# Will this change to a Trainium2 kernel pass its check?

The kernel runs 3 model parts in a row (commandr, nemotron, minicpmd) on the 8 cores of one Trainium2 chip. It is written with Tile and Bass and kept as a source tree under src/, which a build step joins into one file. The check builds it, runs it in the instruction-level simulator with the race detector on, and compares the outputs with a reference. The source before the change passes.

## The change

~~~diff
--- a/src/commandr/layer.py
+++ b/src/commandr/layer.py
@@ -61,20 +61,29 @@
         own = b.yT[:, j, 0:NEXT]
         r.gather(x_next[:, j, :, :], own)
         norm.add(own)
+    def run(jobs):
+        for _, begin, end in jobs:
+            begin()
+            end()
     mine, everyone = norm.rows_buffers()
+    scatter = lambda j: r.scatter(b.recv[j % 2][:], b.part[j % 2][:])
     with Round(k, [t[:] for t in b.recv] + [x_next[:], everyone], 7) as r:
-        for j, jobs in enumerate(pieces):
-            for _, begin, end in jobs:
-                begin()
-                end()
-            if j:
-                finish(j - 1, r)
-            r.scatter(b.recv[j % 2][:], b.part[j % 2][:])
+        run(pieces[0])
+        scatter(0)
+        run(pieces[1])
+        scatter(1)
+        finish(0, r)
+        run(pieces[2][:4])
+        k.stream.hold()
+        run(pieces[2][4:])
+        scatter(2)
+        finish(1, r)
         filler.fill(4)
-        finish(NEXT_OWN - 1, r)
+        finish(2, r)
         norm.rows()
         r.gather_rows(everyone, mine)
         filler.fill(4)
+    k.stream.release(everyone.bitcast(BF)[0:1, 0:16])
 def last_piece(k, b):
     i = NEXT_OWN % 2
     with Round(k, [b.recv[i][:]], 1) as r:
--- a/src/nemotron/layer.py
+++ b/src/nemotron/layer.py
@@ -62,6 +62,7 @@
         k.nc.vector.tensor_copy(out=b.own1[:, j, :], in_=ps[:])
         norm.add(send[:, j, :])
     mine, everyone = norm.rows_buffers()
+    k.stream.hold()
     with Round(k, [t[:] for t in recv] + [b.x1[:], everyone], 7) as r:
         for j in range(OWN):
             mlp.project(k, b, j, (0, 1, 3), evac)
@@ -69,7 +70,6 @@
         fill(2)
         finish(0, r)
         last()
-        k.stream.hold()
         finish(1, r)
         fill(2)
         finish(2, r)
~~~

## Review

The diff reorders scatter and finish and adds a stream hold and release in src/commandr/layer.py, and moves a hold in src/nemotron/layer.py. What do the lines of src/commandr/layer.py around the changed Round show about pieces, buffers and fills?

~~~text
$ cat -n src/commandr/layer.py | sed -n '1,80p'
1	from src.commandr import attention, buffers, ffn, loads, norm, out, qkv, residual
2	from src.commandr.config import KT, NEXT, NEXT_OWN, OWN, TOKENS, TT
3	from src.common import handover, rope
4	from src.common.exchange import Round
5	from src.common.hw import BF, P
6	from src.common.vectors import Vectors
7	def spread(tile):
8	    pairs = tile.rearrange("t (a b) -> t a b", b=2)
9	    return [pairs[:, :, 0], pairs[:, :, 1]]
10	def start(k, prompt):
11	    b = buffers.make(k)
12	    b.vectors = Vectors(k, "c", {"gain": k.ins["commandr_g_a"]})
13	    k.stream.push(prompt)
14	    b.angles = rope.Angles(k, "c", {n: k.ins[f"commandr_{n}"] for n in ("cos", "sin")}, TOKENS, spread)
15	    return b
16	def project(k, b):
17	    prompt = [[k.stream[f"c.x{tt}.{i}"] for i in range(2)] for tt in range(TT)]
18	    norm.normalize(k, 0, prompt[0])
19	    b.gain = b.vectors.turn(4)["gain"]
20	    for tt, x in enumerate(prompt):
21	        proj = qkv.Projection(k, b, tt, ((0, 1), (2, 3))[tt % 2])
22	        flip = lambda i: norm.flip(k, tt, x, b.hT, b.gain, i, 6 + i // norm.STEP % 2)
23	        flip(0)
24	        flip(8)
25	        proj.step(0)
26	        flip(16)
27	        proj.step(8)
28	        flip(24)
29	        k.stream.free(*(f"c.x{tt}.{i}" for i in range(2)))
30	        if tt:
31	            qkv.rotate(k, b, tt - 1, (4, 5))
32	        if tt < TT - 1:
33	            norm.normalize(k, tt + 1, prompt[tt + 1])
34	        proj.step(16)
35	        if tt == 0:
36	            b.cos, b.sin = b.angles.turn(5)
37	        proj.step(24)
38	        proj.evacuate()
39	def feed(k, b, between):
40	    b.xcol = residual.load(k)
41	    chunks = ffn.steps(k, b, ((2, 3), (0, 1)))
42	    next(chunks)
43	    qkv.rotate(k, b, TT - 1, (4, 5))
44	    next(chunks)
45	    for _ in attention.steps(k, b):
46	        next(chunks)
47	    b.xT = k.arena.get("c.xT", [P, OWN, TOKENS], BF)
48	    residual.flip(k, b.xcol, b.xT, 4)
49	    between()
50	    for _ in chunks:
51	        pass
52	    buffers.make_out(k, b)
53	def add_up(k, b, j, banks):
54	    ps = handover.fold(k, banks[j % len(banks)], b.recv[j % 2], [b.xT[:, j, :]])
55	    k.nc.scalar.copy(out=b.yT[:, j, :], in_=ps[:])
56	def hand_over(k, b, x_next, norm, filler):
57	    pieces = [out.piece(k, b, j, (1, 2, 3)) for j in range(NEXT_OWN)]
58	    filler.add(out.piece(k, b, NEXT_OWN, (4, 5)))
59	    def finish(j, r):
60	        add_up(k, b, j, (6, 7))
61	        own = b.yT[:, j, 0:NEXT]
62	        r.gather(x_next[:, j, :, :], own)
63	        norm.add(own)
64	    mine, everyone = norm.rows_buffers()
65	    with Round(k, [t[:] for t in b.recv] + [x_next[:], everyone], 7) as r:
66	        for j, jobs in enumerate(pieces):
67	            for _, begin, end in jobs:
68	                begin()
69	                end()
70	            if j:
71	                finish(j - 1, r)
72	            r.scatter(b.recv[j % 2][:], b.part[j % 2][:])
73	        filler.fill(4)
74	        finish(NEXT_OWN - 1, r)
75	        norm.rows()
76	        r.gather_rows(everyone, mine)
77	        filler.fill(4)
78	def last_piece(k, b):
79	    i = NEXT_OWN % 2
80	    with Round(k, [b.recv[i][:]], 1) as r:
~~~

The diff names stream.hold and stream.release. Where in the whole of src are hold, release, and the stream's class defined and called?

~~~text
$ grep -rnE 'hold\(|release\(|class |held' src
src/nemotron/layer.py:72:        k.stream.hold()
src/nemotron/layer.py:79:    k.stream.release(everyone.bitcast(BF)[0:1, 0:16])
src/nemotron/layer.py:87:    k.stream.hold()
src/nemotron/layer.py:100:    k.stream.release(landing[0:1, 7, 0:16])
src/commandr/qkv.py:5:class Projection:
src/common/filler.py:1:class Filler:
src/common/arena.py:15:class Arena:
src/common/stream.py:2:class Load:
src/common/stream.py:19:class Stream:
src/common/stream.py:27:        self.held = False
src/common/stream.py:42:    def hold(self):
src/common/stream.py:43:        self.held = True
src/common/stream.py:44:    def release(self, arrival):
src/common/stream.py:45:        self.held = False
src/common/stream.py:54:        while self.queue and not self.held:
src/common/evac.py:1:class Evacuator:
src/common/consts.py:3:class Consts:
src/common/rope.py:7:class Angles:
src/common/vectors.py:2:class Vectors:
src/common/exchange.py:2:class Round:
src/common/norms.py:28:class ColumnNorm:
src/minicpmd/mix.py:29:    k.stream.release(recv[0:1, 7, 0:16])
src/minicpmd/layer.py:27:    k.stream.hold()
src/minicpmd/layer.py:34:    k.stream.release(b.recv[0:1, 7, 0:16])
src/minicpmd/attention.py:97:    k.stream.hold()
src/build.py:43:class Module:
src/build.py:112:            self.edit(n.lineno, line.index(n.name.encode(), line.index(b"class " if isinstance(n, ast.ClassDef) else b"def ", n.col_offset) + 4), n.name, self.prefix + n.name)
~~~

The source already has four calls of hold and four of release, each release with a tile passed to it. What do hold, release and the queue loop of src/common/stream.py do, and what if a load is wanted while held?

~~~text
$ cat -n src/common/stream.py | sed -n '1,80p'
1	from src.common.hw import BF, P, width
2	class Load:
3	    def __init__(self, name, shape, source=None, store=None, clear=None):
4	        self.name, self.shape, self.source = name, shape, source
5	        self.store = store
6	        self.clear = clear
7	    @property
8	    def bytes(self):
9	        n = width(BF)
10	        for s in self.shape[1:]:
11	            n *= s
12	        return n
13	LANES = 4
14	SMALL = 8
15	DESCRIPTOR = 512
16	def cap(out):
17	    dims = [n for n in out.shape[1:] if n > 1]
18	    return {"max_dma_last_dim": DESCRIPTOR} if len(dims) == 1 and dims[0] * width(BF) % DESCRIPTOR == 0 else {}
19	class Stream:
20	    def __init__(self, k, base, size):
21	        self.k, self.base, self.size = k, base, size
22	        self.head = 0
23	        self.queue = []
24	        self.live = {}
25	        self.sems = [k.tc.alloc_semaphore(f"load{i}") for i in range(LANES)]
26	        self.small = [k.tc.alloc_semaphore(f"small{i}") for i in range(SMALL)]
27	        self.held = False
28	        self.gate = k.arena.get("k.gate", [1, 16], BF)
29	    def start(self, tile, out, source, sems=None):
30	        sems = sems or self.small
31	        sem = sems.pop(0)
32	        sems.append(sem)
33	        with self.k.tc.tile_critical(name="load", done={(sem, 16): [tile[:]]}):
34	            self.k.nc.sync.dma_start(out=out, in_=source, **cap(out)).then_inc(sem, 16)
35	    def push(self, loads):
36	        self.queue += loads
37	        self.pump()
38	    def free(self, *names):
39	        for name in names:
40	            del self.live[name]
41	        self.pump()
42	    def hold(self):
43	        self.held = True
44	    def release(self, arrival):
45	        self.held = False
46	        self.k.nc.sync.dma_start(out=self.gate[:], in_=arrival)
47	        self.pump()
48	    def room(self, nbytes):
49	        at = self.head if self.head + nbytes <= self.size else 0
50	        if any(at < end and first < at + nbytes for first, end, _ in self.live.values()):
51	            return None
52	        return at
53	    def pump(self):
54	        while self.queue and not self.held:
55	            load = self.queue[0]
56	            nbytes = -(-load.bytes // 32) * 32
57	            at = self.room(nbytes)
58	            if at is None:
59	                return
60	            self.queue.pop(0)
61	            self.head = at + nbytes
62	            tile = self.k.arena.at(load.name, load.shape, BF, self.base + at)
63	            self.live[load.name] = (at, at + nbytes, tile)
64	            if load.clear:
65	                self.k.nc.gpsimd.memset(load.clear(tile), 0.0)
66	            if load.source is not None:
67	                self.start(tile, load.store(tile) if load.store else tile[:], load.source, self.sems)
68	    def __getitem__(self, name):
69	        assert name in self.live, f"{name} is not loaded; the ring holds {sorted(self.live)}"
70	        return self.live[name][2]
71	def rows_by_partition(ap, first, last):
72	    return ap.rearrange("(p k) m -> p k m", p=P)[:, first:last, :]
73	def rows_by_tile(ap, first, last):
74	    return ap[first * P : last * P, :].rearrange("(k p) m -> p k m", p=P)
~~~

The Round in hand_over uses scatter, gather and gather_rows. Which semaphores and counts does src/common/exchange.py use for these, and does it match arrivals to calls by order?

~~~text
$ cat -n src/common/exchange.py | sed -n '1,80p'
1	from src.common.hw import GROUP
2	class Round:
3	    def __init__(self, k, outs, sends):
4	        self.k, self.used = k, 0
5	        self.guard = k.tc.collective(replica_groups=GROUP, shared_outs=list(outs), sems=sends)
6	    def __enter__(self):
7	        self.cc = self.guard.__enter__()
8	        return self
9	    def __exit__(self, *error):
10	        assert error[0] or self.used == len(self.cc.sems)
11	        return self.guard.__exit__(*error)
12	    def _send(self, dst, src, **form):
13	        sem = self.cc.sems[self.used]
14	        self.used += 1
15	        inc = self.cc.remote_dma_broadcast_einops(dst, src, remote_sem=sem, **form)
16	        return self.cc.wait_inc(sem, inc, acquire=[dst])
17	    def gather(self, dst, src):
18	        return self._send(dst, src, repeat="R p f -> S p R f")
19	    def gather_rows(self, dst, src):
20	        return self._send(dst, src, repeat="R p f -> S (R p) f")
21	    def scatter(self, dst, src):
22	        return self._send(dst, src, rearrange="R p S f -> S p R f")
~~~

The commandr diff splits pieces[2] at 4 jobs. What jobs does out.piece in src/commandr/out.py return, and which loads does each take?

~~~text
$ cat -n src/commandr/out.py | sed -n '1,60p'
1	from src.commandr.config import COLS, FT, HEADS, TOKENS
2	from src.common import gemm
3	from src.common.evac import Evacuator
4	from src.common.hw import CORES, F32, P
5	TILE_US = 2.2
6	def operands(k, b, tile):
7	    c = tile * P // COLS * COLS
8	    o = tile * P - c
9	    w_o, w_down = k.stream[f"c.o.{c}"], k.stream[f"c.down.{c}"]
10	    pairs = [(w_o[:, g, o : o + P], b.mixT[:, g, :]) for g in range(HEADS)]
11	    return pairs + [(w_down[:, f, o : o + P], b.hidT[:, f, :]) for f in range(FT)]
12	def piece(k, b, j, banks):
13	    evac = Evacuator(k)
14	    part = b.part[j % 2]
15	    jobs = []
16	    for core in range(CORES):
17	        box, tile = [], j * CORES + core
18	        def start(core=core, tile=tile, box=box):
19	            ps = k.arena.bank("out", [P, TOKENS], F32, banks[core % len(banks)])
20	            gemm.accumulate(k, ps[:], operands(k, b, tile))
21	            box.append(ps)
22	            if (tile + 1) * P % COLS == 0:
23	                c = tile * P // COLS * COLS
24	                k.stream.free(f"c.o.{c}", f"c.down.{c}")
25	        jobs.append((TILE_US, start, lambda core=core, box=box: evac.copy(part[:, core, :], box[0][:])))
26	    return jobs
~~~

Round sends then calls wait_inc on the same semaphore. Scatter 2 writes recv[0] on peers again, so where in lib are collective, wait_inc and remote_dma_broadcast_einops defined?

~~~text
$ grep -rnE 'def wait_inc|def collective|def remote_dma_broadcast|shared_outs|acquire' lib/concourse
(library or docs, not printed)
~~~

A held stream raises an assertion if a load is not live, so the load order decides. Which loads does src/commandr/loads.py queue and in what sizes?

~~~text
$ cat -n src/commandr/loads.py | sed -n '1,60p'
1	from src.commandr.config import COLS, D, FF, HEADS, KT, OWN, TT
2	from src.common.hw import P
3	from src.common.stream import Load, rows_by_tile
4	QKV_STEP = 8
5	def prompt(k, tt):
6	    x = k.ins["commandr_x"][tt * P : (tt + 1) * P, :]
7	    return [Load(f"c.x{tt}.{i}", [P, D // 2], x[:, i * D // 2 : (i + 1) * D // 2]) for i in range(2)]
8	def qkv(k, i):
9	    out = []
10	    for part, cols in (("q", HEADS * P), ("k", P), ("v", P)):
11	        src = rows_by_tile(k.ins[f"commandr_w_{part}"], i, i + QKV_STEP)
12	        out.append(Load(f"c.{part}.{i}", [P, QKV_STEP, cols], src))
13	    return out
14	def start(k):
15	    groups = [qkv(k, i) for i in range(0, KT, QKV_STEP)]
16	    x = [prompt(k, tt) for tt in range(TT)]
17	    return x[0] + groups[0] + groups[1] + x[1] + groups[2] + groups[3] + x[2]
18	def ffn(k):
19	    out = []
20	    for c in range(0, FF, 2 * P):
21	        cols = min(2 * P, FF - c)
22	        for part in ("gate", "up"):
23	            src = k.ins[f"commandr_w_{part}"][:, c : c + cols]
24	            for i in (0, KT // 2):
25	                out.append(Load(f"c.{part}.{c // P}.{i}", [P, KT // 2, cols], rows_by_tile(src, i, i + KT // 2)))
26	    return out
27	def out(k, j):
28	    res = []
29	    for c in range(j * D // OWN, (j + 1) * D // OWN, COLS):
30	        for part in ("o", "down"):
31	            w = k.ins[f"commandr_w_{part}"]
32	            tiles = w.shape[0] // P
33	            res.append(Load(f"c.{part}.{c}", [P, tiles, COLS], rows_by_tile(w[:, c : c + COLS], 0, tiles)))
34	    return res
~~~

The loads are sized by names from the commandr config. What do the commandr config, the ring plan and its stages say?

~~~text
$ grep -rnE '"ring"|^(OWN|COLS|NEXT|NEXT_OWN|TOKENS|D|FF|FT|HEADS|KT|KB|LOW|TT|P|CORES)\b.* = |c\.(recv|part)' src
src/nemotron/config.py:3:TOKENS = 192
src/nemotron/config.py:4:TT = 2
src/nemotron/config.py:5:D = 3072
src/nemotron/config.py:6:KT = D // P
src/nemotron/config.py:7:OWN = KT // CORES
src/nemotron/config.py:8:HEADS = 3
src/nemotron/config.py:12:NEXT = 32
src/schedule.py:32:    k.root = tc.nc.sync.partition_id() < 1
src/schedule.py:34:    at, size, _, _ = k.arena.plan["ring"]
src/commandr/config.py:4:TOKENS = 384
src/commandr/config.py:5:TT = TOKENS // P
src/commandr/config.py:6:D = 4096
src/commandr/config.py:7:KT = D // P
src/commandr/config.py:8:HEADS = 4
src/commandr/config.py:10:FF = 7168 // CORES
src/commandr/config.py:11:FT = FF // P
src/commandr/config.py:12:NEXT = 192
src/commandr/config.py:13:OWN = 4
src/commandr/config.py:14:NEXT_OWN = 3
src/commandr/config.py:15:COLS = 512
src/commandr/buffers.py:24:    b.part = [get(f"c.part{i}", [P, CORES, TOKENS], BF) for i in range(2)]
src/commandr/buffers.py:25:    b.recv = [get(f"c.recv{i}", [P, CORES, TOKENS], BF) for i in range(2)]
src/common/plan.py:15:SHARED["ring"] = (RING * KB, (TOP - RING) * KB, "start", "end")
src/common/hw.py:7:P = 128
src/common/hw.py:8:CORES = 8
src/common/hw.py:9:KB = 1024
src/minicpmd/config.py:4:D = 2560
src/minicpmd/config.py:5:KT = D // P
src/minicpmd/config.py:6:HEADS = 40
src/minicpmd/config.py:15:FF = 6400 // CORES
src/minicpmd/config.py:16:FT = 7
src/shards.py:2:COLS = (None, EIGHT)
~~~

Commandr piece 2 is tiles 16 to 23 with COLS 512. src/common/plan.py line 15 gives the ring as (TOP - RING) KB. What are TOP and RING there?

~~~text
$ cat -n src/common/plan.py | sed -n '1,40p'
1	from src.common.hw import KB, P
2	CONST, LOW, RING, TOP = 0, 12, 86, 207
3	def pack(base, rows):
4	    out, at = {}, int(base * KB)
5	    for name, size, first, last in rows:
6	        out[name] = (at, size, first, last)
7	        at += -(-size // 32) * 32
8	    return out
9	SHARED = pack(
10	    CONST,
11	    [(f"k.{name}", 2 * P, "start", "end") for name in ("ident", "ones", "mask", "crot", "nrot", "mrot")]
12	    + [("k.columns", 32 * 4, "start", "end"), ("k.gate", 32, "start", "end")],
13	)
14	SHARED["k.ones32"] = (int(11.5 * KB), 4 * P, "start", "end")
15	SHARED["ring"] = (RING * KB, (TOP - RING) * KB, "start", "end")
~~~

Where in tile.py is wait_inc's text on the reuse of recv[0] by scatter 2?

~~~text
$ grep -rnE 'def wait_inc|block_collective|overwrit|every core|peer' lib/concourse/tile.py
(library or docs, not printed)
~~~

Plan.py puts the ring at 86 to 207 KB, so 121 KB. finish calls handover.fold on recv. Which engine reads recv in src/common/handover.py?

~~~text
$ cat -n src/common/handover.py | sed -n '1,40p'
1	from src.common.hw import CORES, F32, P
2	def fold(k, bank, recv, more=()):
3	    n = recv.shape[2]
4	    out = k.arena.bank("fold", [P, n], F32, bank)
5	    parts = [recv[:, r, :] for r in range(CORES)] + list(more)
6	    for i, part in enumerate(parts):
7	        k.nc.tensor.matmul(out[:], lhsT=k.consts.ident[:], rhs=part, start=i == 0, stop=i == len(parts) - 1)
8	    return out
~~~

fold reads recv on nc.tensor. The tile.py grep pointed to wait_inc at 727. Do its lines order a peer's second send behind the read?

~~~text
$ cat -n lib/concourse/tile.py | sed -n '727,806p'
(library or docs, not printed)
~~~

The docstring says that on a block's own semaphore a default wait_inc executes nothing, and that whatever this core afterwards reads from or writes to the buffers in acquire= waits for the arrivals. How the simulator reports cross-core races is open. Does the check on the changed kernel report the reuse of recv[0] by scatter 2 as unordered with a peer's fold of piece 0?

## Verdict

1. The change sends commandr scatter(1) before finish(0) and scatter(2) before finish(1), adds a hold and release there, and moves Nemotron's hold ahead of its Round.
2. Stream: loads.py and the 121 KB ring should place c.o/c.down.2560, 3072 and 3584 at 0-33 KB, free before the commandr hold. The hold likely finds what it uses; release pumps the rest.
3. The gate DMA reads everyone. Any wait cycle there is unlikely, not excluded.
4. part[0] is rewritten by piece 2 on the sending core, where Tile likely tracks the send's read.
5. recv[0] weighs most. scatter(2) writes peers' recv[0], which each peer's fold(0) reads by matmul (handover.py 7). Before, A sent scatter(2) after its gather(1), hence after fold(1), which needed B's scatter(1), sent behind B's gather(0) and fold(0).
6. Now B sends scatter(1) before fold(0). A's scatter(2) follows A's gather(0), which proves only that B sent scatter(0). The wait_inc marker of exchange.py 16 executes nothing on Pool (tile.py 745-746), so A does not wait for B's gather(0). Nothing orders A's write after B's read. The race detector likely reports it.

Forecast: data race.

## The check

~~~text
tile_stack_commandr_nemotron_minicpmd.py: 51 modules, 1956 lines
E   concourse.bass_interp.WorkerRaceCondition: Worker process crashed during simulation: 1 (exit code 1), 2 (exit code 1), 3 (exit code 1), 4 (exit code 1), 5 (exit code 1), 6 (exit code 1), 7 (exit code 1), 8 (exit code 1)
E   Worker 1 raised bass_rust.RaceCondition: Multi-core race on c_recv0_191_2118: prior op issued by core 0, current op issued by core 3 (detected on core 0)
E   WRITE(c_recv0_191_2118) without proper synchronization with prior op READ(c_recv0_191_2118) which is core 0 PE instruction #2782, but this WRITE is only synchronized with core 0 PE instructions through #2598.
E   Prior Instruction I-2390 :  PE Matmult out=[dt.float32@fold_223_2386_set:[[384, 128], [1, 384]]] in=[dt.bfloat16@c_recv0_191_2118_set+1152:[[3072, 128], [1, 384]], dt.bfloat16@k_ident_3_108_set:[[128, 128], [1, 128]]] start_tensor_calc=False stop_tensor_calc=False tile_size=(128, 128) tile_position=(0, 0) ldweights=False  layer=timed_kernel
E   Current Instruction I-2512 :  PL RemoteDMABroadcastHostgenTriggerAnt wait:S[Activation_88]>=94 out=[dt.bfloat16@c_recv0_191_2118_set:[[3072, 128], [1, 3072]]] in=[dt.bfloat16@c_part0_189_2116_set:[[3072, 128], [1, 3072]]] contiguous_bytes=768 remote_sem=116 remote_sem_name=collective_3_88 local_sem_update=SyncUpdate(sync_type='semaphore', id=133, ant_name='DMAHOSTGEN0_88', update_mode='sem-add-imm', update_value=16, update_reg=None) src_stride_d=768 src_stride_i=262144 src_stride_j=0 dst_stride_s=768 dst_stride_i=262144 dst_stride_j=0 dim_i=128 dim_j=1 dst_shared=False cce=0 cce_dtype=0 replica_group_size=8 port_peer_only=False  layer=timed_kernel
E   Prior READ AP: PhysicalAccessPattern(ap=[[3072, 128], [1, 384]], offset=1152, dtype=dt.bfloat16, dynamic_ap_info=None, memref='c_recv0_191_2118', memsetref='c_recv0_191_2118_set', shape_register=None, bass_ap=None)
E   Current WRITE AP: PhysicalAccessPattern(ap=[[3072, 128], [1, 384]], offset=1152, dtype=dt.bfloat16, dynamic_ap_info=None, memref='c_recv0_191_2118', memsetref='c_recv0_191_2118_set', shape_register=None, bass_ap=None)
E   Shadow view of prior READ:669
E   Shadow view of current WRITE:669
E   Prior Instruction Traceback:
E     File "test_sim_stack_commandr_nemotron_minicpmd.py", line 1161, in test_tile_stack_commandr_nemotron_minicpmd
E       _rtest()
E     File "test_sim_stack_commandr_nemotron_minicpmd.py", line 867, in test_tile_stack_commandr_nemotron_minicpmd
E       _ret = tile_stack_commandr_nemotron_minicpmd_kernel(tc, ins, outs)
E     File "src/main.py:5, in tile_stack_commandr_nemotron_minicpmd_kernel
E       schedule__run(tc, ins, outs)
E     File "src/schedule.py:68, in schedule__run
E       commandr_layer__hand_over(k, c, n.x0, norm, filler)
E     File "src/commandr/layer.py:75, in commandr_layer__hand_over
E       finish(0, r)
E     File "src/commandr/layer.py:60, in finish
E       commandr_layer__add_up(k, b, j, (6, 7))
E     File "src/commandr/layer.py:54, in commandr_layer__add_up
E       ps = common_handover__fold(k, banks[j % len(banks)], b.recv[j % 2], [b.xT[:, j, :]])
E     File "src/common/handover.py:7, in common_handover__fold
E       k.nc.tensor.matmul(out[:], lhsT=k.consts.ident[:], rhs=part, start=i == 0, stop=i == len(parts) - 1)
E   Current Instruction Traceback:
E     File "test_sim_stack_commandr_nemotron_minicpmd.py", line 1161, in test_tile_stack_commandr_nemotron_minicpmd
E       _rtest()
E     File "test_sim_stack_commandr_nemotron_minicpmd.py", line 867, in test_tile_stack_commandr_nemotron_minicpmd
E       _ret = tile_stack_commandr_nemotron_minicpmd_kernel(tc, ins, outs)
E     File "src/main.py:5, in tile_stack_commandr_nemotron_minicpmd_kernel
E       schedule__run(tc, ins, outs)
E     File "src/schedule.py:68, in schedule__run
E       commandr_layer__hand_over(k, c, n.x0, norm, filler)
E     File "src/commandr/layer.py:79, in commandr_layer__hand_over
E       scatter(2)
E     File "src/commandr/layer.py:69, in <lambda>
E       scatter = lambda j: r.scatter(b.recv[j % 2][:], b.part[j % 2][:])
E     File "src/common/exchange.py:22, in scatter
...
E       trigger = self.tc.nc.gpsimd.remote_dma_broadcast_einops(
E     File "concourse/bass.py", line 830, in remote_dma_broadcast_einops
E   (The other workers' errors are in this exception's `raised`, and on stderr.)
1 failed
~~~

## Finding the cause

The race is on recv0, a remote write against fold's read, as weighed. A wait that Pool executes on gather 0 before scatter 2 would order it. What else runs on gpsimd in src that such a wait would delay?

~~~text
$ grep -rnE 'gpsimd|block_collective|\.gather\(|_send\(' src
src/nemotron/layer.py:61:        r.gather(b.x1[:, j, :, :], send[:, j, :])
src/nemotron/layer.py:98:        r.gather(landing, b.next[:].rearrange("p j t -> p (j t)"))
src/nemotron/layer.py:102:    k.nc.gpsimd.tensor_copy(out=b.yT[:, :, 0:NEXT], in_=b.next[:])
src/nemotron/write.py:16:    k.nc.gpsimd.memset(b.ynat[:, TT - 1, :, :], 0.0)
src/schedule.py:56:        k.pid = k.nc.gpsimd.partition_id()
src/commandr/layer.py:62:        r.gather(x_next[:, j, :, :], own)
src/commandr/residual.py:9:        k.nc.gpsimd.dma_start(out=out[:, tt, :, :], in_=x[:, :, bass.ds(k.pid * P, P)])
src/common/stream.py:65:                self.k.nc.gpsimd.memset(load.clear(tile), 0.0)
src/common/consts.py:13:        self.k.nc.gpsimd.memset(self.ones[:], 1.0)
src/common/consts.py:15:        self.k.nc.gpsimd.memset(self.ones32[:], 1.0)
src/common/consts.py:21:            self.k.nc.gpsimd.memset(self.columns[value], value)
src/common/consts.py:27:        k.nc.gpsimd.memset(out[:], 0.0)
src/common/consts.py:29:            k.nc.gpsimd.affine_select(
src/common/consts.py:37:        k.nc.gpsimd.memset(out[:], 0.0)
src/common/consts.py:38:        k.nc.gpsimd.affine_select(
src/common/rope.py:25:                self.k.nc.gpsimd.memset(wide[:], fill)
src/common/rope.py:29:                    self.k.nc.gpsimd.tensor_copy(out=part, in_=table[0:rows, t, :])
src/common/exchange.py:12:    def _send(self, dst, src, **form):
src/common/exchange.py:18:        return self._send(dst, src, repeat="R p f -> S p R f")
src/common/exchange.py:20:        return self._send(dst, src, repeat="R p f -> S (R p) f")
src/common/exchange.py:22:        return self._send(dst, src, rearrange="R p S f -> S p R f")
src/minicpmd/mix.py:28:        r.gather(recv[:], send[:].rearrange("p j b -> p (j b)"))
src/minicpmd/turn.py:22:    k.nc.gpsimd.tensor_tensor(out=shape(turn), in0=shape(same), in1=wide[0], op=ALU.mult)
src/minicpmd/turn.py:23:    k.nc.gpsimd.tensor_tensor(out=shape(swap), in0=shape(swap), in1=wide[1], op=ALU.mult)
src/minicpmd/turn.py:24:    k.nc.gpsimd.tensor_tensor(out=turn[:], in0=turn[:], in1=swap[:], op=ALU.add)
src/minicpmd/layer.py:23:    k.nc.gpsimd.memset(b.qrot[:], 0.0)
src/minicpmd/final.py:16:        r.gather(b.sums[:], mine[:])
src/minicpmd/ffn.py:7:    k.nc.gpsimd.memset(b.hid[0:LAST, FT - 1, :], 0.0)
~~~

With block_collective=True wait_inc executes as a Pool wait on its semaphore (tile.py 746-747). Which lib kernels use it?

~~~text
$ grep -rnE block_collective=True lib/concourse
(library or docs, not printed)
~~~

wait_inc in tile.py calls remote_wait_inc with data_deps_only (line 802). Where in bass.py or tile.py is its handling defined?

~~~text
$ grep -rnE 'def remote_wait_inc|data_deps_only' lib/concourse
(library or docs, not printed)
~~~

The gpsimd list shows no compute of Pool in out.py, handover.py or the commandr finish, and with block_collective=True wait_inc executes as a Pool wait. Does a Pool wait on gather 0 give the race detector the missing order on recv[0]?

The message names c_recv0 on core 0: core 3's scatter(2) (src/commandr/layer.py:79) writes it without order behind a matmul of core 0's fold in finish(0) (layer.py:75). Both use recv[0] and belong to one Round. Before the change each core sent scatter(1) behind its gather(0), hence behind fold(0), and finish(1) waited for those arrivals ahead of scatter(2). The change sends scatter(1) before finish(0) and scatter(2) before finish(1), so the arrivals that a core has waited for show only that peers sent scatter(0). The wait_inc of gather(0) executes nothing on Pool. A Pool wait for the peers' gather(0), each sent behind its fold(0), restores the order and leaves the new order of sends in place.

~~~diff
--- a/src/commandr/layer.py
+++ b/src/commandr/layer.py
@@ -59,7 +59,7 @@
     def finish(j, r):
         add_up(k, b, j, (6, 7))
         own = b.yT[:, j, 0:NEXT]
-        r.gather(x_next[:, j, :, :], own)
+        r.gather(x_next[:, j, :, :], own, block=j == 0)
         norm.add(own)
     def run(jobs):
         for _, begin, end in jobs:
--- a/src/common/exchange.py
+++ b/src/common/exchange.py
@@ -9,13 +9,13 @@
     def __exit__(self, *error):
         assert error[0] or self.used == len(self.cc.sems)
         return self.guard.__exit__(*error)
-    def _send(self, dst, src, **form):
+    def _send(self, dst, src, block=False, **form):
         sem = self.cc.sems[self.used]
         self.used += 1
         inc = self.cc.remote_dma_broadcast_einops(dst, src, remote_sem=sem, **form)
-        return self.cc.wait_inc(sem, inc, acquire=[dst])
-    def gather(self, dst, src):
-        return self._send(dst, src, repeat="R p f -> S p R f")
+        return self.cc.wait_inc(sem, inc, acquire=[dst], block_collective=block)
+    def gather(self, dst, src, block=False):
+        return self._send(dst, src, block, repeat="R p f -> S p R f")
     def gather_rows(self, dst, src):
         return self._send(dst, src, repeat="R p f -> S (R p) f")
     def scatter(self, dst, src):
~~~

The check likely passes. Pool holds scatter(2) until the gather(0) of each peer has arrived, and each peer sends that behind its fold of recv[0]. Gather(0) needs scatter(0) arrivals alone, so no cycle of waits is expected. The two holds likely find each needed load in the ring.

~~~text
tile_stack_commandr_nemotron_minicpmd.py: 51 modules, 1956 lines
Relative error of output 0 in the simulator: 4.578e-03
Relative error of output 1 in the simulator: 8.330e-03
Relative error of output 2 in the simulator: 8.889e-03
1 passed
~~~

The fix was run again with one part left out at a time (lines of the changed kernel):
- src/commandr/layer.py:62: needed; without it: E   concourse.bass_interp.WorkerRaceCondition: Worker process crashed during simulation: 1 (exit code 1), 2 (exit code 1), 3 (exit code 1), 4 (exit code 1), 5 (exit code 1), 6 (exit code 1), 7 (exit c
- src/common/exchange.py:12: needed; without it: E   NameError: name 'block' is not defined
- src/common/exchange.py:16: needed; without it: E   TypeError: common_exchange__Round.gather() got an unexpected keyword argument 'block'

## Why

In src/commandr/layer.py, scatter(0) and scatter(2) write the peers' recv[0] inside one Round. The changed kernel raised a RaceCondition on c_recv0: core 3's scatter(2), line 79, against a matmul of core 0's fold in finish(0), line 75. The change put scatter(1) ahead of finish(0) and scatter(2) ahead of finish(1), so nothing awaited before scatter(2) showed that the peers had folded recv[0]. With block_collective set on the wait of gather(0), the check passed with the new send order kept; without the edit at line 62 it raised WorkerRaceCondition again.

In these runs the second scatter into recv[0] held where it followed a wait for something each peer sends after its fold of recv[0], and raced where, of this Round's sends, it followed only a wait for the peers' scatter(0).

Read before the verdict: src/commandr/layer.py:1-80, src/common/stream.py:1-80, src/common/exchange.py:1-80, src/commandr/out.py:1-60, src/commandr/loads.py:1-60, src/common/plan.py:1-40, src/common/handover.py:1-40, lib/concourse/tile.py:727-806.
